# Will this change to a Trainium2 kernel pass its check?

The kernel runs 3 model parts in a row (internlm, longf, tinymoe) on the 8 cores of one Trainium2 chip. It is written with Tile and Bass and kept as a source tree under src/, which a build step joins into one file. The check builds it, runs it in the instruction-level simulator with the race detector on, and compares the outputs with a reference. The source before the change passes.

## The change

~~~diff
--- a/src/score.py
+++ b/src/score.py
@@ -3,8 +3,8 @@
 q J10 J11 K0 J12 F2 S0 J13 R3
 J20 T0 J21 K1 V0 J22 F3 S1 J23 R4 C
 J30 T1 J31 K2 V1 J32 F4 S2 J33
-J40 T2 J41 K3 V2 J42 S3 J43 y3 O1 T3
-K4 V3 O2 O0 S4 O3
+J40 T2 J41 K3 V2 J42 S3 J43 y3 T3
+K4 V3 O1 O2 O0 S4 O3
 """
 CROSSING = """
 X0 P0 H0 X1 P1 H1 Q0 N y2
@@ -12,11 +12,12 @@
 LONGF = """
 X2 x1 U1@1 U2@1 U3@1 P2 H2 a0 n0 T4 a1 a2 V4 g0 g1
 n1 x2 E1@2 g2 g3 y2
-n2 n3 n4 n5 O4 B M w0 t0 v0 w1 X3 P3 H3 t1 v1
-n6 Q1 w2 x3 U4@3 U0@3 Y0@3 E2@3 w3 t2 v2 y4 t3 v3 W o0
+n2 n3 n4 n5 n6 O4 B M w0 Q1 y8
 """
 TINYMOE = """
-m0 m1 L0 m2 A0 Y1 Y2 L1 o1 D0 A1 E3 Y3 L2 o2 D1 A2 E4 Y4 D2
-u0 u1 u2 d0 d1 d2 d3 d4 d5 o3 L3 A3 D3 L4 A4 D4 Z0 o4 Z1 Z2
+m0 x3 U4@3 U0@3 Y0@3 E2@3 m1 L0 m2 A0
+t0 v0 w1 X3 P3 H3 t1 v1 w2 t2 v2 w3 Y1 t3 v3 Y2 W o0
+L1 D0 A1 E3 Y3 L2 o1 D1 A2 E4 Y4 D2 o2
+L3 A3 u0 u1 u2 D3 d0 d1 d2 d3 d4 d5 o3 L4 A4 D4 Z0 o4 Z1 Z2
 """
 
~~~

## Review

The diff moves words such as X3, P3 and H3 from the string LONGF to TINYMOE in a score file, moves n6 and Q1 inside LONGF and O1 inside the first string, and adds y8. Question: where do the names LONGF, TINYMOE and CROSSING occur in src/, and which code reads these strings?

~~~text
$ grep -rnE 'LONGF|TINYMOE|CROSSING|score' src
src/score.py:9:CROSSING = """
src/score.py:12:LONGF = """
src/score.py:18:TINYMOE = """
src/schedule.py:3:from src import score
src/schedule.py:157:        for words in (score.INTERNLM, score.CROSSING, score.LONGF, score.TINYMOE):
src/internlm/attention.py:7:def score(k, plan, i, g):
src/internlm/attention.py:9:    out = ring.take("score", [P, i + 1, P], F32)
src/internlm/attention.py:17:    scores = [score(k, plan, i, g)[:].rearrange("t j r -> t (j r)") for g in range(QUERIES)]
src/internlm/attention.py:20:    softmax(k.nc, flat, scores, SCALE, plan.small.take()[:])
src/common/program.py:21:        self.scores = Banks(self.arena, [4, 5])
src/common/softmax.py:2:def softmax(nc, weights, scores, scale, small):
src/common/softmax.py:4:    for n, score in enumerate(scores):
src/common/softmax.py:5:        nc.vector.reduce_max(low[:, n : n + 1], score, axis=FREE, negate=True)
src/common/softmax.py:7:    for n, score in enumerate(scores):
src/common/softmax.py:9:        nc.scalar.activation(weights[n], score, FN.Exp, bias=bias[:, one], scale=scale, accum_out=total[:, one])
src/common/softmax.py:11:    for n in range(len(scores)):
src/longf/attention.py:21:def score(k, plan, group, h):
src/longf/attention.py:23:    out = k.scores.take("score2", [group.count, width], F32)
src/longf/attention.py:33:    scores = [score(k, plan, group, h)[:] for h in range(HEADS)]
src/longf/attention.py:36:    softmax(k.nc, flat, scores, SCALE, plan.small.take()[: group.count])
~~~

The strings are read in src/schedule.py, lines 157 and after, in the order INTERNLM, CROSSING, LONGF, TINYMOE. Question: which function does each letter of the diff stand for, and what does the loop do at each word?

~~~text
$ cat -n src/schedule.py | sed -n '1,80p'
1	import re
2	from contextlib import ExitStack
3	from src import score
4	from src.common.exchange import exchange
5	from src.common.pe import keep_warm
6	from src.common.program import Program
7	from src.common.types import F32, P
8	from src.internlm import attention as attention1
9	from src.internlm import loads as loads1
10	from src.internlm import output as output1
11	from src.internlm import qkv as qkv1
12	from src.internlm import tokens as tokens1
13	from src.internlm.config import STEPS as STEPS1
14	from src.internlm.config import TILES as TILES1
15	from src.internlm.plan import Plan as Plan1
16	from src.longf import attention as attention2
17	from src.longf import loads as loads2
18	from src.longf import near, own
19	from src.longf import qkv as qkv2
20	from src.longf import tokens as tokens2
21	from src.longf.plan import Plan as Plan2
22	from src.tinymoe import experts as experts3
23	from src.tinymoe import loads as loads3
24	from src.tinymoe import output as output3
25	from src.tinymoe import tokens as tokens3
26	from src.tinymoe.plan import Plan as Plan3
27	QUARTER = STEPS1 // 4
28	class Schedule:
29	    def __init__(self, k):
30	        self.k, self.core, self.pool_core = k, k.nc.sync.partition_id(), k.nc.gpsimd.partition_id()
31	        self.one, self.two, self.three = Plan1(k), Plan2(k), Plan3(k)
32	        self.links = ExitStack()
33	        self.link = self.mark = None
34	        self.steps = self.internlm() | self.longf() | self.tinymoe()
35	    def connect(self, outs, sends, stream=None):
36	        self.links.close()
37	        self.link = self.links.enter_context(exchange(self.k.tc, outs, sends, stream))
38	    def play(self, words):
39	        for word in words.split():
40	            name, numbers, mark = re.fullmatch(r"([A-Za-z])(\d*)(?:@(\d+))?", word).groups()
41	            self.mark = mark and int(mark)
42	            self.steps[name](*map(int, numbers))
43	    def load(self, loads):
44	        self.k.stream.load(loads, self.mark)
45	    def begin(self):
46	        self.load(loads1.first_loads(self.k, self.one))
47	        self.connect([t[:] for t in self.one.mix_all[:-1] + self.one.y_all[:-1]], 2 * (TILES1 - 1))
48	    def internlm(self):
49	        k, p = self.k, self.one
50	        return {
51	            "I": lambda: self.load(loads1.output_loads(k, p)),
52	            "R": lambda i: tokens1.statistics(k, p, i, self.pool_core),
53	            "F": lambda i: tokens1.flip_tokens(k, p, i),
54	            "G": lambda c: tokens1.fold_gain(k, p, c),
55	            "J": lambda i, q: qkv1.project(k, p, i, range(q * QUARTER, (q + 1) * QUARTER)),
56	            "K": lambda i: qkv1.flip_heads(k, p, i),
57	            "S": lambda i: attention1.weigh(k, p, i),
58	            "T": lambda i: attention1.flip_weights(k, p, i),
59	            "V": lambda i: attention1.mix_values(k, self.link, p, i),
60	            "O": lambda i: output1.project_out(k, self.link, p, i),
61	            "U": lambda i: output1.store_output(k, p, i),
62	        }
63	    def longf(self):
64	        k, p = self.k, self.two
65	        def flip_tokens(j):
66	            tokens2.keep_rows(k, p, self.one, j)
67	            tokens2.flip_tokens(k, p, self.one, j)
68	        def near_links():
69	            last = (self.one.mix_all[-1], self.one.y_all[-1])
70	            self.connect([t[:] for t in (p.near_mix_all, *p.near_parts, *last)], 5, "near")
71	        def last_links():
72	            arrivals = (p.mix_all, p.midT_all, p.parts, self.three.parts, self.three.y_all)
73	            self.connect([t[:] for t in arrivals] + [p.y_rows[:, :]], 6, "last")
74	        group = attention2.near_group()
75	        tile = attention2.tile_group
76	        near_steps = (
77	            lambda: near.begin_projection(k, p, self.one),
78	            lambda: near.end_projection(k, p),
79	            lambda: near.flip_mid(k, p),
80	            lambda: near.lift(k, p),
~~~

Line 157 of src/schedule.py, printed above, loops over the four strings. Question: what do the remaining letters stand for, and in what order does the loop near line 157 treat the strings?

~~~text
$ cat -n src/schedule.py | sed -n '81,160p'
81	            lambda: near.begin_lower(k, p),
82	            lambda: near.lower(k, self.link, p),
83	            lambda: near.finish(k, p),
84	        )
85	        near_attention = (
86	            lambda: attention2.weigh(k, p, group),
87	            lambda: attention2.flip_weights(k, p, group),
88	            lambda: (attention2.mix_values(k, p, group, p.near_mix[:]), attention2.gather_near(self.link, p)),
89	        )
90	        own_steps = (
91	            lambda: attention2.scatter_own(self.link, p),
92	            lambda: own.project(k, p),
93	            lambda: own.gather_mid(k, self.link, p),
94	            lambda: own.scatter_parts(self.link, p),
95	            lambda: (own.finish(k, self.link, p), own.store_output(k, p)),
96	        )
97	        return {
98	            "x": lambda n: k.marks.mark(n),
99	            "C": lambda: k.consts.late(),
100	            "y": lambda n: keep_warm(k.nc, k.flips.take("warm", [P, 512], F32)[:], p.w_o[:, 0, 0:512], 2 * n),
101	            "N": lambda: near.constants(k, p),
102	            "g": lambda n: near.spread_norm(k, p, n),
103	            "X": flip_tokens,
104	            "P": lambda j: qkv2.project(k, p, j),
105	            "H": lambda j: qkv2.flip_heads(k, p, j),
106	            "Q": lambda n: (near_links, last_links)[n](),
107	            "q": lambda: self.load(loads2.head_loads(k, p, self.pool_core)),
108	            "b": lambda: self.load(loads2.bias_loads(k, p, self.core)),
109	            "r": lambda: self.load(loads2.row_loads(k, p)),
110	            "B": lambda: self.load(loads2.step_bias_loads(k, p)),
111	            "W": lambda: self.load(loads2.own_loads(k, p, self.core)),
112	            "w": lambda j: attention2.weigh(k, p, tile(j)),
113	            "t": lambda j: attention2.flip_weights(k, p, tile(j)),
114	            "v": lambda j: attention2.mix_values(k, p, tile(j), p.mix[:, j * 128 : (j + 1) * 128]),
115	            "a": lambda n: near_attention[n](),
116	            "n": lambda n: near_steps[n](),
117	            "o": lambda n: own_steps[n](),
118	            "u": lambda f: own.lift(k, p, f),
119	            "d": lambda s: own.lower(k, p, s),
120	        }
121	    def tinymoe(self):
122	        k, p = self.k, self.three
123	        rows = self.two.near_y[:]
124	        sums, hidden = {}, {}
125	        def lift(x):
126	            sums[x] = experts3.lift(k, p, x)
127	        def gate(x):
128	            hidden[x] = experts3.gate(k, p, x, sums[x])
129	        def lower(x):
130	            if x == 0:
131	                self.sums = experts3.output_banks(k)
132	            experts3.lower(k, p, x, hidden[x], self.sums)
133	        token_steps = (
134	            lambda: tokens3.flip_tokens(k, p, rows),
135	            lambda: tokens3.scales(k, p, rows),
136	            lambda: tokens3.factors(k, p),
137	        )
138	        last_steps = (
139	            lambda: (output3.partial(k, p, self.sums, rows), output3.scatter(self.link, p)),
140	            lambda: output3.gather(k, self.link, p),
141	            lambda: output3.store(k, p),
142	        )
143	        return {
144	            "M": lambda: self.load(loads3.small_loads(k, p)),
145	            "E": lambda x: self.load(loads3.lift_loads(k, p, x)),
146	            "Y": lambda x: self.load(loads3.lower_loads(k, p, x)),
147	            "m": lambda n: token_steps[n](),
148	            "L": lift,
149	            "A": gate,
150	            "D": lower,
151	            "Z": lambda n: last_steps[n](),
152	        }
153	def run(tc, ins, outs, stack):
154	    with tc.manual_schedule():
155	        s = Schedule(Program(tc, ins, outs, stack))
156	        s.begin()
157	        for words in (score.INTERNLM, score.CROSSING, score.LONGF, score.TINYMOE):
158	            s.play(words)
159	        s.links.close()
~~~

Those lines gave each letter's function: x is marks.mark, Q1 is last_links, X/P/H are longf tokens and qkv, O1 of the first string is output1.project_out, and @3 marks the loads of Y0 and E2. Question: what is the whole old order in src/score.py?

~~~text
$ cat -n src/score.py | sed -n '1,24p'
1	INTERNLM = """
2	R0 F0 G0 R1 I G1 b r E0 J00 J01 F1 J02 J03 R2
3	q J10 J11 K0 J12 F2 S0 J13 R3
4	J20 T0 J21 K1 V0 J22 F3 S1 J23 R4 C
5	J30 T1 J31 K2 V1 J32 F4 S2 J33
6	J40 T2 J41 K3 V2 J42 S3 J43 y3 O1 T3
7	K4 V3 O2 O0 S4 O3
8	"""
9	CROSSING = """
10	X0 P0 H0 X1 P1 H1 Q0 N y2
11	"""
12	LONGF = """
13	X2 x1 U1@1 U2@1 U3@1 P2 H2 a0 n0 T4 a1 a2 V4 g0 g1
14	n1 x2 E1@2 g2 g3 y2
15	n2 n3 n4 n5 O4 B M w0 t0 v0 w1 X3 P3 H3 t1 v1
16	n6 Q1 w2 x3 U4@3 U0@3 Y0@3 E2@3 w3 t2 v2 y4 t3 v3 W o0
17	"""
18	TINYMOE = """
19	m0 m1 L0 m2 A0 Y1 Y2 L1 o1 D0 A1 E3 Y3 L2 o2 D1 A2 E4 Y4 D2
20	u0 u1 u2 d0 d1 d2 d3 d4 d5 o3 L3 A3 D3 L4 A4 D4 Z0 o4 Z1 Z2
21	"""
~~~

Schedule lines 49 to 152 showed that moved words such as X3, P3 and H3 reach tiles through plan objects. Question: where are the areas, rings and banks set in src/common?

~~~text
$ grep -rnE 'Ring\(|Banks\(|Arena|\.side|place\(|def |\.free|release|class ' src/common
src/common/arena.py:9:def size_of(shape, dtype):
src/common/arena.py:11:class Arena:
src/common/arena.py:12:    def __init__(self, tc, stack):
src/common/arena.py:17:    def fresh(self, name):
src/common/arena.py:20:    def claim(self, name, at, size, life):
src/common/arena.py:27:    def put(self, name, shape, dtype, at):
src/common/arena.py:30:    def sbuf(self, name, shape, dtype, at, life):
src/common/arena.py:33:    def psum(self, name, shape, dtype, bank):
src/common/arena.py:37:class Area:
src/common/arena.py:38:    def __init__(self, arena, start, end):
src/common/arena.py:40:    def _room(self, name, shape, dtype, count=1):
src/common/arena.py:45:    def take(self, name, shape, dtype, life):
src/common/arena.py:47:    def ring(self, name, shape, dtype, count, life):
src/common/arena.py:48:        return Ring(self.arena, name, shape, dtype, self._room(name, shape, dtype, count), count, life)
src/common/arena.py:49:class Banks:
src/common/arena.py:50:    def __init__(self, arena, banks, width=1):
src/common/arena.py:52:    def take(self, name, shape, dtype):
src/common/arena.py:56:class Ring:
src/common/arena.py:57:    def __init__(self, arena, name, shape, dtype, at, count, life):
src/common/arena.py:61:    def take(self):
src/common/stream.py:5:class Load:
src/common/stream.py:10:class Stream:
src/common/stream.py:11:    def __init__(self, tc, marks, ring=24, soft=8):
src/common/stream.py:15:    def load(self, loads, mark=None):
src/common/order.py:2:class Marks:
src/common/order.py:3:    def __init__(self, nc):
src/common/order.py:5:    def mark(self, n):
src/common/order.py:7:    def hold(self, tc, instruction, n, reason):
src/common/evac.py:2:def copy(nc, engine, out, src):
src/common/evac.py:7:def scaled(nc, engine, out, src, scale):
src/common/consts.py:3:def keep(nc, tile, columns, compare, base, step, fill):
src/common/consts.py:7:class Consts:
src/common/consts.py:8:    def __init__(self, nc, area):
src/common/consts.py:23:    def late(self):
src/common/consts.py:27:    def row(self, which, rows, width, matrix=None):
src/common/exchange.py:3:class Exchange:
src/common/exchange.py:4:    def __init__(self, handle):
src/common/exchange.py:6:    def _send(self, out, src, **pattern):
src/common/exchange.py:11:    def gather(self, out, src, pattern, **sizes):
src/common/exchange.py:13:    def scatter(self, out, src, pattern, **sizes):
(69 lines in all)
~~~

The old score.py ends at line 21; old line 15 places X3 P3 H3 before n6 and Q1 of line 16, and the change puts Q1 before them. src/common/arena.py holds claim, Area, Banks and Ring from line 20 on. Question: what does a claim do with the previous holder of the same bytes?

~~~text
$ cat -n src/common/arena.py | sed -n '1,70p'
1	from math import prod
2	from src.common.types import BYTES
3	SLOT = 36_864
4	A, B, C, D = (n * SLOT for n in range(4))
5	SMALL = 4 * SLOT
6	END = 212_800
7	BANK = 2048
8	PHASES = ("load", "attn1", "proj1", "attn2", "crit2", "ffn2", "moe", "moe2", "out")
9	def size_of(shape, dtype):
10	    return -(-prod(shape[1:]) * BYTES[dtype] // 32) * 32
11	class Arena:
12	    def __init__(self, tc, stack):
13	        self.pool = stack.enter_context(tc.sbuf_pool(name="arena", bufs=1))
14	        self.banks = stack.enter_context(tc.psum_pool(name="banks", bufs=1))
15	        self.spots = []
16	        self.count = 0
17	    def fresh(self, name):
18	        self.count += 1
19	        return f"{name}_{self.count}"
20	    def claim(self, name, at, size, life):
21	        first, last = (PHASES.index(x) for x in (life.split("-") * 2)[:2])
22	        assert at % 32 == 0 and at + size <= END, (name, at, size)
23	        for other, lo, hi, since, until in self.spots:
24	            clash = at < hi and lo < at + size and first <= until and since <= last
25	            assert not clash, f"{name} and {other} share bytes"
26	        self.spots.append((name, at, at + size, first, last))
27	    def put(self, name, shape, dtype, at):
28	        label = self.fresh(name)
29	        return self.pool.tile(list(shape), dtype, name=label, tag=label, offset=at)
30	    def sbuf(self, name, shape, dtype, at, life):
31	        self.claim(name, at, size_of(shape, dtype), life)
32	        return self.put(name, shape, dtype, at)
33	    def psum(self, name, shape, dtype, bank):
34	        assert bank + -(-prod(shape[1:]) * BYTES[dtype] // BANK) <= 8, name
35	        label = self.fresh(name)
36	        return self.banks.tile(list(shape), dtype, name=label, tag=label, offset=bank * BANK)
37	class Area:
38	    def __init__(self, arena, start, end):
39	        self.arena, self.at, self.end = arena, start, end
40	    def _room(self, name, shape, dtype, count=1):
41	        at = self.at
42	        self.at += size_of(shape, dtype) * count
43	        assert self.at <= self.end, f"{name} ends at {self.at}, past {self.end}"
44	        return at
45	    def take(self, name, shape, dtype, life):
46	        return self.arena.sbuf(name, shape, dtype, self._room(name, shape, dtype), life)
47	    def ring(self, name, shape, dtype, count, life):
48	        return Ring(self.arena, name, shape, dtype, self._room(name, shape, dtype, count), count, life)
49	class Banks:
50	    def __init__(self, arena, banks, width=1):
51	        self.arena, self.places, self.turn = arena, banks[::width], 0
52	    def take(self, name, shape, dtype):
53	        bank = self.places[self.turn % len(self.places)]
54	        self.turn += 1
55	        return self.arena.psum(name, shape, dtype, bank)
56	class Ring:
57	    def __init__(self, arena, name, shape, dtype, at, count, life):
58	        self.arena, self.name, self.shape, self.dtype, self.at, self.count, self.turn = arena, name, list(shape), dtype, at, count, 0
59	        self.size = size_of(shape, dtype)
60	        arena.claim(name, at, self.size * count, life)
61	    def take(self):
62	        at = self.at + self.size * (self.turn % self.count)
63	        self.turn += 1
64	        return self.arena.put(self.name, self.shape, self.dtype, at)
~~~

Schedule lines 71 to 73 showed that last_links passes mix_all, midT_all, parts and y_rows of the longf plan. Question: where does src/longf/plan.py place these and when, against the tiles of X3, P3 and H3?

~~~text
$ cat -n src/longf/plan.py | sed -n '1,80p'
1	from src.common.arena import D, Ring
2	from src.common.memory import BIASES, EARLY, GATHERED, LATE, WEIGHTS2, WORK, WORK_END, X_OWN, Y_ALL
3	from src.common.types import BF16, CORES, F32, P
4	from src.longf.config import HALF, HEADS, HIDDEN_STEPS, NEAR, NEAR_PARTS, NEAR_TILES, NORMS, OWN, QKV, ROWS, STEPS, TILES, TOKENS, WIDTH
5	class Plan:
6	    def __init__(self, k):
7	        a = k.arena
8	        s = k.area(WEIGHTS2, X_OWN)
9	        self.w_qkv = s.take("w2_qkv", [P, STEPS, QKV], BF16, "load-attn2")
10	        self.w_o = s.take("w2_o", [P, STEPS, WIDTH], BF16, "load-ffn2")
11	        self.w_up = s.take("w2_up", [P, STEPS, HIDDEN_STEPS * P], BF16, "load-ffn2")
12	        self.w_down = s.take("w2_down", [P, HIDDEN_STEPS, WIDTH], BF16, "load-ffn2")
13	        s = k.area(BIASES, WORK)
14	        self.rows = s.take("rows", [ROWS, WIDTH], BF16, "load-ffn2")
15	        self.b_up = s.take("b_up", [HIDDEN_STEPS, P], BF16, "load-ffn2")
16	        self._attention(k)
17	        self._near(k)
18	        self._own(k)
19	    def _attention(self, k):
20	        s = k.area(EARLY, LATE)
21	        self.weights = s.ring("weights2", [P, 3, P], BF16, 4, "attn2-crit2")
22	        self.weightsT = s.ring("weights2T", [P, 3, P], BF16, 4, "attn2-crit2")
23	        self.small = s.ring("small2", [P, 4, HEADS], F32, 4, "attn2-crit2")
24	        self.qkv = s.take("qkv2", [P, TILES, QKV], BF16, "attn2-crit2")
25	        self.qkT = s.take("qk2T", [P, 2, TOKENS], BF16, "attn2-crit2")
26	        s = k.area(WORK, WORK_END - 1760)
27	        self.mix = s.take("mix2", [P, TOKENS], BF16, "attn2-ffn2")
28	        self.mix_all = s.take("mix2_all", [P, CORES, OWN], BF16, "attn2-ffn2")
29	        self.near_wide = s.take("near_wide", [NEAR, WIDTH], BF16, "crit2")
30	        self.weighted, self.flipped = {}, {}
31	    def _near(self, k):
32	        s = k.area(LATE, LATE + 12_288)
33	        self.xT = s.ring("x2T", [P, STEPS, P], BF16, 2, "attn2")
34	        self.near_mix = s.take("near_mix", [P, NEAR], BF16, "attn2-crit2")
35	        self.near_mix_all = s.take("near_mix_all", [P, CORES, NEAR], BF16, "attn2-crit2")
36	        self.near_mask = s.take("near_mask", [NEAR, NEAR_TILES * P], BF16, "attn2-crit2")
37	        self.picks = [s.take("pick", [P, NEAR], BF16, "attn2-crit2") for _ in range(2)]
38	        self.near_hidden = s.take("near_hidden", [P, HIDDEN_STEPS, NEAR], BF16, "crit2")
39	        self.near_mid = s.take("near_mid", [NEAR, WIDTH], BF16, "crit2")
40	        self.near_midT = s.take("near_midT", [P, STEPS, NEAR], BF16, "crit2")
41	        self.near_part = [s.take("near_part", [NEAR, width], BF16, "crit2") for width in NEAR_PARTS]
42	        s = k.area(D + 1536, GATHERED)
43	        self.norms = s.take("norms", [P, len(NORMS), WIDTH], BF16, "attn2-ffn2")
44	        s = k.area(GATHERED, GATHERED + 12_288)
45	        self.near_parts = [s.take("near_parts", [NEAR, CORES, width], BF16, "attn2-crit2") for width in NEAR_PARTS]
46	        s = k.area(Y_ALL, Y_ALL + 4096)
47	        self.near_sum = s.take("near_sum", [NEAR, WIDTH], F32, "crit2")
48	        s = k.area(WORK_END - 1760, WORK_END)
49	        self.near_y = s.take("near_y", [NEAR, WIDTH], BF16, "crit2-out")
50	        self.scratch = s.ring("scratch2", [P, 24], F32, 2, "crit2-ffn2")
51	    def _own(self, k):
52	        s = k.area(Y_ALL + 12_288, BIASES)
53	        self.part = s.take("part2", [P, CORES, STEPS, OWN], BF16, "ffn2")
54	        self.mid = s.take("mid2", [P, HALF], BF16, "ffn2")
55	        self.midT = s.take("mid2T", [P, STEPS, OWN], BF16, "ffn2")
56	        s = k.area(X_OWN, Y_ALL)
57	        self.sum = s.take("sum2", [P, HALF], F32, "ffn2")
58	        self.total = s.take("total2", [P, STEPS, OWN], BF16, "ffn2")
59	        s = k.area(WEIGHTS2, WEIGHTS2 + 4608)
60	        self.hidden = s.take("hidden2", [P, HIDDEN_STEPS, TOKENS], BF16, "ffn2-out")
61	        self.wide = s.take("wide2", [P, HALF], BF16, "ffn2-out")
62	        self.y = s.take("y2", [P, HALF], BF16, "ffn2-out")
63	        s = k.area(GATHERED + 12_288, GATHERED + 20_480)
64	        self.midT_all = s.take("mid2T_all", [P, CORES, STEPS, OWN], BF16, "attn2-ffn2")
65	        self.x_own = s.take("x2_own", [P, HALF], BF16, "attn2-ffn2")
66	        self.biases = s.take("biases", [P, HIDDEN_STEPS + STEPS], BF16, "attn2-ffn2")
67	        self.eighth = s.take("b_down_eighth", [P, STEPS], F32, "attn2-ffn2")
68	        s = k.area(D + 28_672, D + 36_864)
69	        self.parts = s.take("parts2", [P, CORES, STEPS * OWN], BF16, "attn2-ffn2")
70	        self.x_rows = k.nc.dram_tensor("x2_rows", [TOKENS, WIDTH], BF16)
71	        self.y_rows = k.nc.dram_tensor("y2_rows", [TOKENS, WIDTH], BF16)
~~~

Arena.claim compares byte ranges and declared phases, not the order of play, and longf plan lines 20 to 33 end weights2, qkv2, qk2T at crit2 and the x2T ring at attn2, while X3 now follows m0 to A0. Hazard one: tinymoe tiles may lie over them. Question: where does the tinymoe plan place its tiles, and with which lives?

~~~text
$ cat -n src/tinymoe/plan.py | sed -n '1,60p'
1	from src.common.arena import A, B, C, D
2	from src.common.memory import GATHERED, WORK, WORK_END, Y_ALL
3	from src.common.types import BF16, CORES, F32, P
4	from src.tinymoe.config import COLUMNS, EXPERTS, HIDDEN, HIDDEN_STEPS, SOURCE_WIDTH, STEPS, TOKENS, WIDTH
5	MATRIX = 12_288
6	PLACES = (
7	    (A, "attn1-moe", A + 2 * MATRIX, "attn1-moe"),
8	    (B, "load-moe", B + 2 * MATRIX, "load-moe"),
9	    (C + MATRIX, "ffn2-moe", C, "moe"),
10	    (A, "moe2", A + 2 * MATRIX, "moe2"),
11	    (B, "moe2", B + 2 * MATRIX, "moe2"),
12	)
13	class Plan:
14	    def __init__(self, k):
15	        a = k.arena
16	        self.gate, self.up, self.down = [], [], []
17	        for lift, lift_life, lower, lower_life in PLACES:
18	            self.gate.append(a.sbuf("gate", [P, STEPS, HIDDEN], BF16, lift, lift_life))
19	            self.up.append(a.sbuf("up", [P, STEPS, HIDDEN], BF16, lift + MATRIX, lift_life))
20	            self.down.append(a.sbuf("down", [P, HIDDEN_STEPS, WIDTH], BF16, lower, lower_life))
21	        s = k.area(Y_ALL, Y_ALL + 12_288)
22	        self.hT = s.take("hT", [P, STEPS, TOKENS], BF16, "moe-moe2")
23	        self.root = s.take("root3", [P, TOKENS], F32, "moe-moe2")
24	        self.factor = s.take("factor", [P, EXPERTS, TOKENS], F32, "moe-moe2")
25	        self.gated = s.ring("gated", [P, HIDDEN_STEPS, TOKENS], F32, 2, "moe-moe2")
26	        self.lifted = s.ring("lifted", [P, HIDDEN_STEPS, TOKENS], F32, 2, "moe-moe2")
27	        self.hidden = s.ring("hidden3", [P, HIDDEN_STEPS, TOKENS], BF16, 2, "moe-moe2")
28	        s = k.area(WORK + 13_824, WORK_END - 1760)
29	        self.mean_square = s.take("mean_square3", [TOKENS, 1], F32, "moe")
30	        self.scale = s.take("scale3", [TOKENS, 1], F32, "moe")
31	        self.high = s.take("high", [TOKENS, 1], BF16, "moe")
32	        self.low = s.take("low", [TOKENS, 1], F32, "moe")
33	        self.scales = s.take("scales", [TOKENS, 2, TOKENS], BF16, "moe")
34	        self.junk = a.sbuf("junk3", [TOKENS, SOURCE_WIDTH], BF16, D, "moe")
35	        s = k.area(Y_ALL - 256, Y_ALL)
36	        self.gain = s.take("gain3", [P, STEPS // 2, 2], BF16, "attn2-moe2")
37	        self.gates = s.take("gates", [TOKENS, EXPERTS], BF16, "attn2-moe2")
38	        s = k.area(GATHERED, GATHERED + 12_288)
39	        self.parts = s.take("parts3", [TOKENS, CORES, COLUMNS], F32, "ffn2-out")
40	        self.y_all = s.take("y3_all", [TOKENS, CORES, COLUMNS], BF16, "ffn2-out")
41	        self.total = s.take("total3", [TOKENS, COLUMNS], BF16, "ffn2-out")
42	        self.part = a.sbuf("part3", [TOKENS, WIDTH], F32, C, "moe2-out")
~~~

The plans take EARLY, LATE, WORK and GATHERED from src/common/memory.py, imported on line 2 of src/longf/plan.py. Question: what offsets do these names hold, so that x2T, weights2 and the tinymoe tiles can be compared?

~~~text
$ cat -n src/common/memory.py | sed -n '1,30p'
1	from src.common.arena import C, D, END
2	from src.common.program import CONSTANTS_END
3	WEIGHTS2 = CONSTANTS_END
4	X_OWN = WEIGHTS2 + 23_040
5	Y_ALL = X_OWN + 2560
6	BIASES = Y_ALL + 5 * 4096
7	WORK = BIASES + 1792
8	WORK_END = END
9	EARLY = C
10	LATE = C + 12_288
11	GATHERED = D + 8192
~~~

Memory.py sets LATE to C + 12288 and the tinymoe MATRIX is 12288, so gate[2] starts exactly at the x2T ring; gate[2] is declared ffn2-moe, x2T attn2. Hazard two: hT at Y_ALL, and U0 after m0. Question: who writes and reads xT, hT, y_all and gate, and where is y_all placed?

~~~text
$ grep -rnE 'y_all|[pn]\.xT|self\.xT|hT\b|\.gate\b|xT\[|Y_ALL|keep_rows|near_sum|marks' src
src/tinymoe/tokens.py:10:        k.nc.vector.tensor_scalar_mul(plan.hT[:, n, :], bank[:, n % SOURCE_STEPS, :], plan.gain[:, n // 2, n % 2 : n % 2 + 1])
src/tinymoe/experts.py:6:    for w in (plan.gate[x], plan.up[x]):
src/tinymoe/experts.py:9:            chain(k.nc, bank[:, f, :], [(w[:, s, f * P : (f + 1) * P], plan.hT[:, s, :]) for s in range(STEPS)])
src/tinymoe/output.py:17:    link.gather(plan.y_all[:], plan.total[:], "R t c -> S t R c")
src/tinymoe/output.py:19:    k.nc.sync.dma_start(out=k.outs[2][:, :], in_=plan.y_all[:].rearrange("t r c -> t (r c)"))
src/tinymoe/plan.py:2:from src.common.memory import GATHERED, WORK, WORK_END, Y_ALL
src/tinymoe/plan.py:16:        self.gate, self.up, self.down = [], [], []
src/tinymoe/plan.py:18:            self.gate.append(a.sbuf("gate", [P, STEPS, HIDDEN], BF16, lift, lift_life))
src/tinymoe/plan.py:21:        s = k.area(Y_ALL, Y_ALL + 12_288)
src/tinymoe/plan.py:22:        self.hT = s.take("hT", [P, STEPS, TOKENS], BF16, "moe-moe2")
src/tinymoe/plan.py:35:        s = k.area(Y_ALL - 256, Y_ALL)
src/tinymoe/plan.py:40:        self.y_all = s.take("y3_all", [TOKENS, CORES, COLUMNS], BF16, "ffn2-out")
src/tinymoe/loads.py:13:    for name, tile in (("gate", plan.gate[x]), ("up", plan.up[x])):
src/schedule.py:47:        self.connect([t[:] for t in self.one.mix_all[:-1] + self.one.y_all[:-1]], 2 * (TILES1 - 1))
src/schedule.py:66:            tokens2.keep_rows(k, p, self.one, j)
src/schedule.py:69:            last = (self.one.mix_all[-1], self.one.y_all[-1])
src/schedule.py:72:            arrivals = (p.mix_all, p.midT_all, p.parts, self.three.parts, self.three.y_all)
src/schedule.py:98:            "x": lambda n: k.marks.mark(n),
src/schedule.py:128:            hidden[x] = experts3.gate(k, p, x, sums[x])
src/internlm/tokens.py:20:    xT = plan.flipped[i] = plan.xT.take()
src/internlm/tokens.py:25:        copy(k.nc, engine, xT[:, half * HALF : (half + 1) * HALF, :], bank[:])
src/internlm/output.py:10:    link.gather(plan.y_all[i][:], y[:], "R t c -> S t R c")
src/internlm/output.py:13:    k.nc.sync.dma_start(out=rows, in_=plan.y_all[i][:].rearrange("t r c -> t (r c)"))
src/internlm/plan.py:2:from src.common.memory import BIASES, GATHERED, WORK, WORK_END, X_OWN, Y_ALL
src/internlm/plan.py:17:        self.xT = Ring(a, "xT", [P, STEPS, P], BF16, D, 2, "attn1")
src/internlm/plan.py:22:        self.y_all = [a.sbuf("y_all", [P, CORES, COLUMNS], BF16, Y_ALL + 4096 * ORDER.index(i), "load-attn2") for i in tiles]
src/internlm/qkv.py:15:            k.nc.tensor.matmul(out[:, at : at + width], lhsT=xT[:, s, :], rhs=rhs, start=start, stop=stop, skip_group_check=True)
src/common/stream.py:11:    def __init__(self, tc, marks, ring=24, soft=8):
src/common/stream.py:12:        self.tc, self.nc, self.marks, self.count = tc, tc.nc, marks, 0
src/common/stream.py:21:                    self.marks.hold(self.tc, self.tc.active_crit_inst, mark, "loads beside no urgent exchange")
src/common/order.py:4:        self.nc, self.marks = nc, {}
src/common/order.py:6:        self.marks[n] = self.nc.tensor.nop()
src/common/order.py:9:        tc.add_manual_dep(instruction, self.marks[n].ins.name, info, reason=reason)
src/common/memory.py:5:Y_ALL = X_OWN + 2560
src/common/memory.py:6:BIASES = Y_ALL + 5 * 4096
src/common/program.py:11:        self.marks = Marks(self.nc)
src/common/program.py:12:        self.stream = Stream(tc, self.marks)
src/longf/tokens.py:6:    return before.y_all[FIRST_TILE + j][:, 0:SOURCE_CORES, :].rearrange("t r c -> t (r c)")
src/longf/tokens.py:7:def keep_rows(k, plan, before, j):
src/longf/tokens.py:10:    plan.flipped[j] = plan.xT.take()
(48 lines in all)
~~~

Internlm plan line 22 puts y_all at Y_ALL + 4096 * ORDER.index(i), a load with a mark goes through marks.hold, and longf tokens line 10 takes x2T at flip time. Tinymoe/loads.py line 13 takes plan.gate[x] for its loads. Question: what do the docs say of tiles placed with offset= on shared bytes?

~~~text
$ grep -rnE 'offset=|share.{0,20}bytes|overlap.{0,60}(tile|slot)|(tile|slot).{0,60}overlap|released|stale' docs
(library or docs, not printed)
~~~

The grep in docs pointed to programming-models/02-tile.md, lines 48 to 65: tiles placed with offset= can lie on the same bytes, and the first write to such a tile waits for the last use of every tile written there before it. Question: what happens there when the tile written earlier, gate[2], is read again after x2T of X3 is written over it: is it a refusal, a cycle, or a report at the read?

~~~text
$ cat -n docs/trainium-docs/programming-models/02-tile.md | sed -n '44,68p'
(library or docs, not printed)
~~~

The page states that a tile's first write on shared bytes waits for the last use of the tiles written there before it. Applied here, x2T of X3 waits on L2, which stands behind X3 and P3 in the manual order. Question: does the check end in that deadlock?

## Verdict

1. The change moves X3 P3 H3 from before Q1, x3 and E2@3 (old score.py 15-16) to after m0, E2@3 and A0.
2. memory.py 10 sets LATE = C + 12288. tinymoe/plan.py 5, 9 and 18 put gate[2] at C + 12288. longf/plan.py 32-33 put the x2T ring first at LATE. They share bytes.
3. Before, X3 took x2T (longf/tokens.py 10) and P3 used it before E2 loaded gate[2]; the load waited for that use.
4. Now E2 writes gate[2] first. 02-tile.md 48 makes the first write of X3's x2T wait for the last use of gate[2], which is L2 (experts.py 6-9). L2 stands after X3 and P3 under manual_schedule (schedule.py 154), so it likely waits behind them on the tensor engine: a cycle.
5. Arena.claim (arena.py 20-26) compares declared phases, attn2 against ffn2-moe, and does not see the new order.
6. weights2 at C shares bytes with down[2]; Y2 still follows t3 and v3, so that stays ordered.
7. hT at Y_ALL (tinymoe/plan.py 21-22) shares the y_all region (internlm/plan.py 22), and m0 now precedes U0. ORDER was not read, so this is open; it could likely only add another wait of the same kind.
8. Moved O1 and the earlier Q1 were not followed into exchange.py and stay open, weighed lower. The cycle of step 4 decides.

Forecast: deadlock.

## The check

~~~text
tile_stack_internlm_longf_tinymoe.py: 36 modules, 1150 lines
E   concourse.bass_interp.DeadlockException: Deadlock detected!
E   Tile x2T_274_1662 (needed by I-1670, InstTensorCopy from src/common/evac.py:6) is waiting for a slot of tag 'x2T_274' (without tag= or offset=, a tile's tag is its name) of pool 'arena' (bufs=1); live tiles on the bytes of that tag's free slots: gate_82_196.
E   If tiles on the same bytes must be live at the same time, give one of them other bytes, for example with offset= or a larger ring window.
Core 0 deadlocked waiting for tile slot x2T_274_1662 (space=SB, bytes=196608, tag=Some("x2T_274_arena_97")) in I-1670
(cores stuck: [0]; every core's waits and its program are in check.log)
1 failed
~~~

## Finding the cause

The check confirmed the deadlock: x2T_274_1662 waits for bytes of gate_82_196. A repair of E2@3 leaves the question of hT against y_all, open before since ORDER was not read. Question: what is ORDER in the internlm plan, and which y_all offsets does it give?

~~~text
$ cat -n src/internlm/plan.py | sed -n '1,60p'
1	from src.common.arena import A, C, D, Ring
2	from src.common.memory import BIASES, GATHERED, WORK, WORK_END, X_OWN, Y_ALL
3	from src.common.types import BF16, CORES, F32, P
4	from src.internlm.config import CHUNKS, COLUMNS, HEAD, QUERIES, STEPS, TILES, TURNED, WEIGHTS, WIDTH
5	ORDER = (1, 2, 3, 4, 0)
6	class Plan:
7	    def __init__(self, k):
8	        a = k.arena
9	        tiles = range(TILES)
10	        self.x = [a.sbuf("x", [P, WIDTH], BF16, C + 4096 * i, "load-attn1") for i in tiles]
11	        size, at, self.w = STEPS // CHUNKS, C + 20_480, []
12	        for c in range(CHUNKS):
13	            self.w.append([])
14	            for name, width in WEIGHTS:
15	                self.w[c].append(a.sbuf(name, [P, size, width], BF16, at, "load-attn1"))
16	                at += size * width * 2
17	        self.xT = Ring(a, "xT", [P, STEPS, P], BF16, D, 2, "attn1")
18	        self.mix_all = [a.sbuf("mix_all", [P, CORES, QUERIES, P], BF16, GATHERED + 4096 * i, "load-proj1") for i in tiles]
19	        self.w_o = a.sbuf("w_o", [P, CORES, QUERIES, COLUMNS], BF16, D + 28_672, "load-proj1")
20	        self.y = Ring(a, "y", [P, COLUMNS], BF16, D, 3, "proj1-attn2")
21	        self.x_own = a.sbuf("x_own", [P, TILES, COLUMNS], BF16, X_OWN, "load-proj1")
22	        self.y_all = [a.sbuf("y_all", [P, CORES, COLUMNS], BF16, Y_ALL + 4096 * ORDER.index(i), "load-attn2") for i in tiles]
23	        self.junk = Ring(a, "junk", [P, WIDTH], BF16, A + 24_576, 1, "load")
24	        s = k.area(WORK, WORK_END)
25	        self.gain = s.take("gain", [P, STEPS], BF16, "load-attn1")
26	        self.cos = s.take("cos", [P, TILES, HEAD // 2], BF16, "load-attn1")
27	        self.sin = s.take("sin", [P, TILES, HEAD // 2], BF16, "load-attn1")
28	        self.root = s.take("root", [P, TILES], F32, "load-attn1")
29	        self.mean_square = s.take("mean_square", [P, TILES], F32, "load-attn1")
30	        self.raw = s.ring("raw", [P, TURNED, HEAD], BF16, 1, "attn1")
31	        self.qk = s.ring("qk", [P, TURNED, HEAD], BF16, 1, "attn1")
32	        self.part = s.ring("part", [P, 2, TURNED, HEAD], BF16, 1, "attn1")
33	        self.qkT = s.take("qkT", [P, TILES, TURNED, P], BF16, "attn1")
34	        self.v = s.take("v", [P, TILES, HEAD], BF16, "attn1")
35	        self.weights = s.ring("weights", [P, TILES, P], BF16, 2, "attn1")
36	        self.weightsT = s.ring("weightsT", [P, TILES, QUERIES, P], BF16, 1, "attn1")
37	        self.small = s.ring("small", [P, 4, QUERIES], F32, 4, "attn1")
38	        self.mix = s.ring("mix", [P, QUERIES, P], BF16, 3, "attn1")
39	        self.flipped, self.projected, self.heads, self.weighted = {}, {}, {}, {}
~~~

The reads around schedule.py line 131 showed that D0 takes output_banks while o1 now follows L2 and D0. Question: which PSUM banks does output_banks use?

~~~text
$ grep -rnE 'Banks\(|\.psum\(|\.take\("|output_banks|^ORDER|FIRST_TILE|^TOKENS|^STEPS|^HIDDEN|^EXPERTS|^WIDTH' src
src/tinymoe/tokens.py:7:    bank = k.flips.take("flip", [P, SOURCE_STEPS, TOKENS], BF16)
src/tinymoe/tokens.py:22:    root = k.sums.take("root", [P, TOKENS], F32)
src/tinymoe/tokens.py:25:    factor = k.sums.take("factor", [P, EXPERTS, TOKENS], F32)
src/tinymoe/experts.py:7:        bank = k.lifts.take("lift", [P, HIDDEN_STEPS, TOKENS], F32)
src/tinymoe/experts.py:27:def output_banks(k):
src/tinymoe/experts.py:28:    return [k.arena.psum("down3", [TOKENS, BANK_COLUMNS], F32, bank) for bank in (1, 6, 7)][: WIDTH // BANK_COLUMNS]
src/tinymoe/config.py:1:TOKENS = 96
src/tinymoe/config.py:2:WIDTH = 1536
src/tinymoe/config.py:4:EXPERTS = 5
src/tinymoe/config.py:5:HIDDEN = 512
src/tinymoe/config.py:6:STEPS = WIDTH // 128
src/tinymoe/config.py:7:HIDDEN_STEPS = HIDDEN // 128
src/tinymoe/plan.py:22:        self.hT = s.take("hT", [P, STEPS, TOKENS], BF16, "moe-moe2")
src/tinymoe/plan.py:23:        self.root = s.take("root3", [P, TOKENS], F32, "moe-moe2")
src/tinymoe/plan.py:24:        self.factor = s.take("factor", [P, EXPERTS, TOKENS], F32, "moe-moe2")
src/tinymoe/plan.py:29:        self.mean_square = s.take("mean_square3", [TOKENS, 1], F32, "moe")
src/tinymoe/plan.py:30:        self.scale = s.take("scale3", [TOKENS, 1], F32, "moe")
src/tinymoe/plan.py:31:        self.high = s.take("high", [TOKENS, 1], BF16, "moe")
src/tinymoe/plan.py:32:        self.low = s.take("low", [TOKENS, 1], F32, "moe")
src/tinymoe/plan.py:33:        self.scales = s.take("scales", [TOKENS, 2, TOKENS], BF16, "moe")
src/tinymoe/plan.py:36:        self.gain = s.take("gain3", [P, STEPS // 2, 2], BF16, "attn2-moe2")
src/tinymoe/plan.py:37:        self.gates = s.take("gates", [TOKENS, EXPERTS], BF16, "attn2-moe2")
src/tinymoe/plan.py:39:        self.parts = s.take("parts3", [TOKENS, CORES, COLUMNS], F32, "ffn2-out")
src/tinymoe/plan.py:40:        self.y_all = s.take("y3_all", [TOKENS, CORES, COLUMNS], BF16, "ffn2-out")
src/tinymoe/plan.py:41:        self.total = s.take("total3", [TOKENS, COLUMNS], BF16, "ffn2-out")
src/schedule.py:100:            "y": lambda n: keep_warm(k.nc, k.flips.take("warm", [P, 512], F32)[:], p.w_o[:, 0, 0:512], 2 * n),
src/schedule.py:131:                self.sums = experts3.output_banks(k)
src/internlm/tokens.py:23:        bank = k.flips.take("flip", [P, HALF, P], BF16)
src/internlm/config.py:1:TOKENS = 640
src/internlm/config.py:2:WIDTH = 2048
src/internlm/config.py:8:STEPS = WIDTH // 128
src/internlm/output.py:5:    out = k.outputs.take("proj", [P, COLUMNS], F32)
src/internlm/plan.py:5:ORDER = (1, 2, 3, 4, 0)
src/internlm/plan.py:25:        self.gain = s.take("gain", [P, STEPS], BF16, "load-attn1")
src/internlm/plan.py:26:        self.cos = s.take("cos", [P, TILES, HEAD // 2], BF16, "load-attn1")
src/internlm/plan.py:27:        self.sin = s.take("sin", [P, TILES, HEAD // 2], BF16, "load-attn1")
src/internlm/plan.py:28:        self.root = s.take("root", [P, TILES], F32, "load-attn1")
src/internlm/plan.py:29:        self.mean_square = s.take("mean_square", [P, TILES], F32, "load-attn1")
src/internlm/plan.py:33:        self.qkT = s.take("qkT", [P, TILES, TURNED, P], BF16, "attn1")
src/internlm/plan.py:34:        self.v = s.take("v", [P, TILES, HEAD], BF16, "attn1")
(124 lines in all)
~~~

ORDER is (1, 2, 3, 4, 0), so y_all[4] starts at Y_ALL + 12288, where the hT area ends: that hazard is closed. The earlier output_banks take PSUM banks 1, 6 and 7 from D0 on. Question: which banks do lifts, flips, sums and outputs in the program use?

~~~text
$ cat -n src/common/program.py | sed -n '1,45p'
1	from src.common.arena import END, SMALL, Area, Arena, Banks
2	from src.common.consts import Consts
3	from src.common.order import Marks
4	from src.common.stream import Stream
5	CONSTANTS_END = SMALL + 1088
6	class Program:
7	    def __init__(self, tc, ins, outs, stack):
8	        self.tc, self.nc, self.ins, self.outs = tc, tc.nc, ins, outs
9	        self.arena = Arena(tc, stack)
10	        self.consts = Consts(self.nc, Area(self.arena, SMALL, CONSTANTS_END))
11	        self.marks = Marks(self.nc)
12	        self.stream = Stream(tc, self.marks)
13	        self.flips = Banks(self.arena, [0, 1])
14	        self.pairs = Banks(self.arena, [2, 3])
15	        self.wide = Banks(self.arena, [2, 3, 4, 5], width=2)
16	        self.turns = Banks(self.arena, [5, 4])
17	        self.mixes = Banks(self.arena, [5])
18	        self.heads = Banks(self.arena, [6])
19	        self.outputs = Banks(self.arena, [7])
20	        self.near = Banks(self.arena, [2, 3], width=2)
21	        self.scores = Banks(self.arena, [4, 5])
22	        self.sums = Banks(self.arena, [6, 7])
23	        self.lifts = Banks(self.arena, [2, 3, 4, 5])
24	        self.lone = Banks(self.arena, [0])
25	    def area(self, start=CONSTANTS_END, end=END):
26	        return Area(self.arena, start, end)
~~~

The changed order puts o1 and o2 after D0, while D0 holds banks 1, 6 and 7. Question: which banks and exchange calls do own.project, own.gather_mid, own.lift and own.lower in src/longf/own.py use?

~~~text
$ cat -n src/longf/own.py | sed -n '1,75p'
1	from src.common.evac import copy
2	from src.common.norms import add_parts, layer_norm_pairs
3	from src.common.pe import chain, cut, flip
4	from src.common.types import ALU, BF16, CORES, F32, FN, P
5	from src.longf.config import EPS, HALF, HIDDEN_STEPS, NORMS, OWN, ROW_O, ROWS, STEPS, TOKENS, WORKERS
6	BLOCKS = HALF // P
7	def norm(k, plan, out, sums, residual, which):
8	    k.nc.vector.tensor_tensor(plan.sum[:], sums, residual[:], ALU.add)
9	    gain, bias = (plan.norms[:, NORMS.index(f"{x}_{which}"), :] for x in "gb")
10	    layer_norm_pairs(k.nc, out[:], plan.sum[:], gain, bias, EPS, plan.scratch.take(), plan.wide[:], k.consts.half[:])
11	def project(k, plan):
12	    out = k.lifts.take("out2", [P, HALF], F32)
13	    pairs = [(k.consts.row(ROW_O, ROWS, OWN), plan.rows[:]), *((plan.mix_all[:, r, :], plan.w_o[:, r, :]) for r in range(WORKERS))]
14	    for n, (lhsT, w) in enumerate(pairs):
15	        for h in range(2):
16	            columns = w[:, h * HALF : (h + 1) * HALF]
17	            k.nc.tensor.matmul(out[h * OWN : (h + 1) * OWN, :], lhsT=lhsT, rhs=columns, start=n == 0, stop=n == len(pairs) - 1)
18	    norm(k, plan, plan.mid, out[:], plan.x_own, "a")
19	    k.nc.vector.tensor_single_scalar(plan.eighth[:], plan.biases[:, HIDDEN_STEPS:], 1.0 / CORES, ALU.mult)
20	def gather_mid(k, link, plan):
21	    bank = k.lone.take("flip", [P, BLOCKS, P], BF16)
22	    flip(k.nc, bank, cut(plan.mid[:]), k.consts.ident)
23	    copy(k.nc, "dve", plan.midT[:].rearrange("p (h b) t -> p b h t", h=2), bank[:].rearrange("p b (h t) -> p b h t", h=2))
24	    link.gather(plan.midT_all[:], plan.midT[:], "R p s t -> S p R s t")
25	def lift(k, plan, f):
26	    bank = k.lifts.take("hidden2", [P, TOKENS], F32)
27	    chain(k.nc, bank[:], [(plan.w_up[:, s, f * P : (f + 1) * P], plan.midT_all[:, :, s, :]) for s in range(STEPS)])
28	    k.nc.scalar.activation(plan.hidden[:, f, :], bank[:], FN.Gelu_apprx_tanh, bias=plan.biases[:, f : f + 1])
29	def lower(k, plan, s):
30	    bank = k.lifts.take("down2", [P, TOKENS], F32)
31	    chain(k.nc, bank[:], [(plan.w_down[:, f, s * P : (s + 1) * P], plan.hidden[:, f, :]) for f in range(HIDDEN_STEPS)])
32	    sums, bias = bank[:].rearrange("p (r t) -> p r t", t=OWN), plan.eighth[:, s : s + 1]
33	    if s % 2:
34	        k.nc.scalar.activation(plan.part[:, :, s, :], sums, FN.Identity, bias=bias)
35	    else:
36	        k.nc.vector.tensor_scalar_add(plan.part[:, :, s, :], sums, bias)
37	def scatter_parts(link, plan):
38	    link.scatter(plan.parts[:], plan.part[:].rearrange("p r s t -> p r (s t)"), "R p S c -> S p R c")
39	def finish(k, link, plan):
40	    add_parts(k.nc.vector, plan.total[:].rearrange("p s t -> p (s t)"), plan.parts[:])
41	    bank = k.lone.take("flip", [P, BLOCKS, P], BF16)
42	    for s in range(STEPS):
43	        h, b = divmod(s, BLOCKS)
44	        k.nc.tensor.transpose(bank[h * OWN : (h + 1) * OWN, b, :], plan.total[:, s, :], k.consts.ident[:])
45	    norm(k, plan, plan.y, bank[:].rearrange("p b c -> p (b c)"), plan.mid, "m")
46	    link.gather(plan.y_rows[:, :], plan.y[:], "R (h t) c -> S (R t) (h c)", h=2)
47	def store_output(k, plan):
48	    k.nc.sync.dma_start(out=k.outs[1][:, :], in_=plan.y_rows[:, :])
~~~

Longf tokens lines 6 to 10 take x2T and read y_all of the internlm plan. Question: which tiles and banks do keep_rows and flip_tokens read and write at X3, beyond x2T?

~~~text
$ cat -n src/longf/tokens.py | sed -n '1,25p'
1	from src.common.evac import copy
2	from src.common.pe import cut, flip
3	from src.common.types import BF16, P
4	from src.longf.config import FIRST_TILE, SOURCE_CORES, STEPS
5	def rows_of(before, j):
6	    return before.y_all[FIRST_TILE + j][:, 0:SOURCE_CORES, :].rearrange("t r c -> t (r c)")
7	def keep_rows(k, plan, before, j):
8	    k.nc.sync.dma_start(out=plan.x_rows[j * P : (j + 1) * P, :], in_=rows_of(before, j))
9	def flip_tokens(k, plan, before, j):
10	    plan.flipped[j] = plan.xT.take()
11	    bank = k.flips.take("flip", [P, STEPS, P], BF16)
12	    flip(k.nc, bank, cut(rows_of(before, j)), k.consts.ident)
13	    copy(k.nc, "dve", plan.flipped[j][:], bank[:])
~~~

The load E2@3 goes through Stream.load with mark 3 (src/common/stream.py, of which only single lines are printed so far). Question: in what queue order do loads run there?

~~~text
$ cat -n src/common/stream.py | sed -n '1,45p'
1	from dataclasses import dataclass
2	from itertools import cycle, groupby
3	from typing import Any
4	@dataclass(frozen=True)
5	class Load:
6	    tile: Any
7	    out: Any
8	    src: Any
9	    queue: str = "sync"
10	class Stream:
11	    def __init__(self, tc, marks, ring=24, soft=8):
12	        self.tc, self.nc, self.marks, self.count = tc, tc.nc, marks, 0
13	        self.hard = cycle([tc.alloc_semaphore(f"stream_{n}") for n in range(ring)])
14	        self.soft = cycle([tc.alloc_semaphore(f"soft_{n}") for n in range(soft)])
15	    def load(self, loads, mark=None):
16	        for _, group in groupby(loads, key=lambda load: id(load.tile)):
17	            group = [(next(self.soft if load.queue == "gpsimd" else self.hard), load) for load in group]
18	            self.count += 1
19	            with self.tc.tile_critical(name=f"load_{self.count}", done={(sem, 16): [load.tile] for sem, load in group}):
20	                if mark is not None:
21	                    self.marks.hold(self.tc, self.tc.active_crit_inst, mark, "loads beside no urgent exchange")
22	                for sem, load in group:
23	                    getattr(self.nc, load.queue).dma_start(out=load.out, in_=load.src).then_inc(sem, 16)
~~~

Tokens lines 5 to 13 show that X3 reads y_all and writes x2T, x_rows and a tile of the flips banks 0 and 1, and own.py uses lifts banks 2 to 5 and lone bank 0, apart from D0's 1, 6 and 7. Question: does closing the near link at Q1 before X3 reads y_all[-1] leave that read ordered?

~~~text
$ cat -n src/common/exchange.py | sed -n '1,50p'
1	from contextlib import contextmanager
2	from src.common.types import CHIP
3	class Exchange:
4	    def __init__(self, handle):
5	        self.handle, self.used = handle, 0
6	    def _send(self, out, src, **pattern):
7	        sem = self.handle.sems[self.used]
8	        self.used += 1
9	        got = self.handle.remote_dma_broadcast_einops(out, src, remote_sem=sem, **pattern)
10	        self.handle.wait_inc(sem, got, acquire=[out])
11	    def gather(self, out, src, pattern, **sizes):
12	        self._send(out, src, repeat=pattern, sizes=sizes)
13	    def scatter(self, out, src, pattern, **sizes):
14	        self._send(out, src, rearrange=pattern, sizes=sizes)
15	@contextmanager
16	def exchange(tc, outs, sends, stream=None):
17	    with tc.collective(replica_groups=CHIP, shared_outs=outs, sems=sends, stream=stream) as handle:
18	        yield Exchange(handle)
~~~

Exchange lines 6 to 10 acquire out at each send, and O4 still precedes Q1, so the read of y_all by X3 likely stays ordered; the lines for the collective's close were not read. Question: does the kernel pass once E2@3 follows H3?

The message says that x2T_274_1662, written by the tensor copy at src/common/evac.py:6, waits for bytes on which gate_82_196 is live. The x2T ring starts at LATE = C + 12288 (longf/plan.py 32-33, memory.py 10), and gate[2] starts at C + MATRIX, the same byte (tinymoe/plan.py 5, 9 and 18). The diff plays E2@3 on the first TINYMOE line, before X3 on the second. The load of gate[2] therefore comes first, and the copy of X3 (longf/tokens.py 13) must wait until L2 has read gate[2]. L2 is played after X3 and P3, so the order of manual_schedule never reaches it. In the old order X3 and P3 preceded E2@3. The phases declared to Arena.claim did not show the exchange of the two.

~~~diff
--- a/src/score.py
+++ b/src/score.py
@@ -15,8 +15,8 @@
 n2 n3 n4 n5 n6 O4 B M w0 Q1 y8
 """
 TINYMOE = """
-m0 x3 U4@3 U0@3 Y0@3 E2@3 m1 L0 m2 A0
-t0 v0 w1 X3 P3 H3 t1 v1 w2 t2 v2 w3 Y1 t3 v3 Y2 W o0
+m0 x3 U4@3 U0@3 Y0@3 m1 L0 m2 A0
+t0 v0 w1 X3 P3 H3 E2@3 t1 v1 w2 t2 v2 w3 Y1 t3 v3 Y2 W o0
 L1 D0 A1 E3 Y3 L2 o1 D1 A2 E4 Y4 D2 o2
 L3 A3 u0 u1 u2 D3 d0 d1 d2 d3 d4 d5 o3 L4 A4 D4 Z0 o4 Z1 Z2
 """
~~~

The check likely passes: the load of gate[2] waits for the reads of x2T by P3, which now stand ahead of it, and L2 still follows the load. The rest of the new order stays. The remaining risk is another tile of the moved steps that still meets a live neighbour.

~~~text
tile_stack_internlm_longf_tinymoe.py: 36 modules, 1150 lines
Relative error of output 0 in the simulator: 3.731e-03
Relative error of output 1 in the simulator: 7.224e-03
Relative error of output 2 in the simulator: 8.281e-03
1 passed
~~~

## Why

In src/score.py the change plays E2@3 before X3. The x2T ring starts at LATE = C + 12288 (src/longf/plan.py, src/common/memory.py), and gate[2] starts at C + MATRIX, the same byte (src/tinymoe/plan.py). By 02-tile.md, the first write of an SBUF tile placed with offset= waits for the last use of tiles written earlier on its bytes. L2, which reads gate[2], stood behind X3 and P3. Tile's scheduler stopped the build: x2T_274_1662, needed by the copy in src/common/evac.py, waited for bytes where gate_82_196 was live. With E2@3 alone moved to just after H3, the check passed. To carry away: with x2T and gate[2] on shared bytes, the orders that played X3 and P3 before E2@3 passed, and the order that played E2@3 before X3, with L2 after P3, deadlocked.

Read before the verdict: src/schedule.py:1-80, src/schedule.py:81-160, src/score.py:1-24, src/common/arena.py:1-70, src/longf/plan.py:1-80, src/tinymoe/plan.py:1-60, src/common/memory.py:1-30, docs/trainium-docs/programming-models/02-tile.md:44-68.
